# Will this change to a Trainium2 kernel pass its check?

The kernel runs 3 model parts in a row (glmedge, zamba, falcon3) on the 8 cores of one Trainium2 chip. It is written with Tile and Bass and kept as a source tree under src/, which a build step joins into one file. The check builds it, runs it in the instruction-level simulator with the race detector on, and compares the outputs with a reference. The source before the change passes.

## The change

~~~diff
--- a/src/common/kernel.py
+++ b/src/common/kernel.py
@@ -1,6 +1,7 @@
 from src.common.arena import Arena
 from src.common.consts import Consts
 from src.common.exchange import Exchange
+from src.common.pipeline import Pipeline
 from src.common.root import Root
 from src.common.stream import Stream
 from src.common.tables import Tables
@@ -16,6 +17,7 @@
         self.root = Root(self)
         self.tables = Tables(self.nc)
         self.stream = Stream(self)
+        self.pipe = Pipeline(self)
         self.loom.stream = Side(self.stream.flow(), 26000)
         self.vectors = Vectors(self)
         self.early_rank = self.nc.gpsimd.partition_id()
--- /dev/null
+++ b/src/common/pipeline.py
@@ -0,0 +1,27 @@
+class Pipeline:
+    def __init__(self, k):
+        self.k, self.nc, self.turn = k, k.nc, 0
+        self.filled, self.by_act, self.by_dve = (k.tc.alloc_semaphore(f"pipe_{name}") for name in ("filled", "by_act", "by_dve"))
+    def piece(self, products, used, evacuate=None):
+        self.turn += 1
+        done = {}
+        with self.k.tc.tile_critical(name=f"pipe_{self.turn}", done=done) as section:
+            for bank, stationary, moving, first, last in products:
+                matmul = self.nc.tensor.matmul(bank, stationary, moving, start=first, stop=last)
+            matmul.then_inc(self.filled, 1)
+            done[self.filled, 1] = used
+            if evacuate:
+                done |= evacuate()
+        self.k.stream.mark = section.name
+    def act(self, emit):
+        self.nc.scalar.wait_ge(self.filled, 1)
+        emit().then_inc(self.by_act, 1)
+    def dve(self, emit, after_act=0):
+        self.nc.vector.wait_ge(self.filled, 1)
+        if after_act:
+            self.nc.vector.wait_ge(self.by_act, after_act)
+        emit().then_inc(self.by_dve, 1)
+    def copy_out(self, on_dve, out, bank, finished):
+        (self.dve if on_dve else self.act)(lambda: (self.nc.vector.tensor_copy if on_dve else self.nc.scalar.copy)(out, bank))
+        return {(self.by_dve if on_dve else self.by_act, 1): finished}
+
--- a/src/common/stream.py
+++ b/src/common/stream.py
@@ -23,7 +23,7 @@
         _, tile, pieces, run = self.queue.popleft()
         section = self.load(tile, *pieces, run=run)
         if self.mark:
-            self.k.tc.add_manual_dep(section, self.mark.ins.name, BEHIND, reason="the stream follows PE")
+            self.k.tc.add_manual_dep(section, self.mark, BEHIND, reason="the stream follows PE")
         return sum(dst.nbytes() for dst, _ in pieces)
     def flow(self):
         while True:
@@ -51,6 +51,8 @@
     def __getitem__(self, at):
         n, columns = at if isinstance(at, tuple) else (at, slice(None))
         return self.tiles[n // self.each][:, n % self.each, columns]
+    def tiles_of(self, first, last):
+        return self.tiles[first // self.each : -(-last // self.each)]
 def in_turn(*each):
     for loads in zip(*each):
         yield from loads
--- a/src/common/tables.py
+++ b/src/common/tables.py
@@ -3,17 +3,17 @@
 class Tables:
     def __init__(self, nc):
         self.nc, self.loaded = nc, None
-    def _use(self, name):
+    def use(self, name):
         if self.loaded != name:
             self.nc.scalar.preload_act_table_set(name)
             self.loaded = name
     def exp(self, out, in_, **how):
-        self._use(LOG_EXP)
+        self.use(LOG_EXP)
         self.nc.scalar.activation(out, in_, ACT.Exp, **how)
     def log(self, out, in_, **how):
-        self._use(LOG_EXP)
+        self.use(LOG_EXP)
         self.nc.scalar.activation(out, in_, ACT.Ln, **how)
     def silu(self, out, in_, **how):
-        self._use(SILU)
+        self.use(SILU)
         self.nc.scalar.activation(out, in_, ACT.Silu, **how)
 
--- a/src/glmedge/mlp.py
+++ b/src/glmedge/mlp.py
@@ -1,30 +1,43 @@
 from src.common.exchange import sums
 from src.common.norms import rstd_of_parts
 from src.common.residual import PARTIAL
+from src.common.tables import SILU as SILU_SET
 from src.common.transposes import turn
-from src.common.types import ALU, BF16, CORES, KT, OWN, P, TILES, WIDTH
+from src.common.types import ACT, ALU, BF16, CORES, KT, OWN, P, TILES, WIDTH
 from src.glmedge.config import EPS, HIDDEN
 from src.glmedge.plan import FACTORS, HID, HID_T, SILU
 HALF, BLOCKS = HIDDEN // 2, HIDDEN // P
+EACH = 4
 def factor(k, g, i):
     yield k.exchange.left(("b", i))
     g.factor[i] = g.stat(i, place=FACTORS)
     rstd_of_parts(k, g.factor[i][:], sums(k.exchange.b[i][:]), WIDTH, EPS)
 def gate_up(k, g, i, halves):
-    nc = k.nc
-    banks = [[k.arena.main(2 * half + n, "gate_up") for n in range(2)] for half in halves]
-    for n in range(KT):
-        x = k.exchange.operand(i, n)
-        for half, bank in zip(halves, banks):
-            at = slice(half * HALF, half * HALF + HALF)
-            for to, w in zip(bank, (g.gate, g.up)):
-                k.stream.mark = nc.tensor.matmul(to[:, :HALF], x, w[n, at], start=n == 0, stop=n == KT - 1)
-        yield 2 * HALF * len(halves)
-    for half, (gate, up) in zip(halves, banks):
-        silu = k.arena.tile(SILU, [P, HALF], BF16, "silu", half)
-        k.tables.silu(silu[:], gate[:, :HALF], scale=g.factor[i][:])
-        hid = g.hid[i, half] = k.arena.tile(HID, [P, HALF], BF16, "hid", half)
-        nc.vector.scalar_tensor_tensor(hid[:], up[:, :HALF], g.factor[i][:], silu[:], ALU.mult, ALU.mult)
+    nc, pipe, factor = k.nc, k.pipe, g.factor[i]
+    banks = {half: [k.arena.main(2 * half + n, "gate_up") for n in range(2)] for half in halves}
+    silu = {half: k.arena.tile(SILU, [P, HALF], BF16, "silu", half) for half in halves}
+    for half in halves:
+        g.hid[i, half] = k.arena.tile(HID, [P, HALF], BF16, "hid", half)
+    def evacuate():
+        for count, half in enumerate(halves, 1):
+            gate, up = banks[half]
+            pipe.act(lambda: nc.scalar.activation(silu[half][:], gate[:, :HALF], ACT.Silu, scale=factor[:]))
+            out = g.hid[i, half][:]
+            pipe.dve(lambda: nc.vector.scalar_tensor_tensor(out, up[:, :HALF], factor[:], silu[half][:], ALU.mult, ALU.mult), after_act=count)
+        finished = [factor, *(t for half in halves for t in (*banks[half], silu[half], g.hid[i, half]))]
+        return {(pipe.by_act, len(halves)): [], (pipe.by_dve, len(halves)): finished}
+    for first in range(0, KT, EACH):
+        products = [
+            (bank[:, :HALF], k.exchange.operand(i, n), w[n, slice(half * HALF, half * HALF + HALF)], n == 0, n == KT - 1)
+            for n in range(first, first + EACH) for half in halves for bank, w in zip(banks[half], (g.gate, g.up))
+        ]
+        used = [k.exchange.b[i], *(t for w in (g.gate, g.up) for t in w.tiles_of(first, first + EACH))]
+        if first + EACH < KT:
+            pipe.piece(products, used + [bank for half in halves for bank in banks[half]])
+        else:
+            k.tables.use(SILU_SET)
+            pipe.piece(products, used, evacuate)
+        yield 2 * HALF * len(halves) * EACH
 def turn_hidden(k, g, i, half):
     if half == 0:
         g.hid_t[i] = k.arena.tile(HID_T, [P, BLOCKS, P], BF16, "hid_t", i)
@@ -34,15 +47,14 @@
     (k.nc.scalar.copy if half else k.nc.vector.tensor_copy)(to, bank[:, : BLOCKS // 2, :])
     yield HALF
 def down(k, g, i):
-    nc = k.nc
+    pipe, hid_t = k.pipe, g.hid_t[i]
     partial = k.arena.tile(PARTIAL, [P, CORES, OWN + 2], BF16, "partial", i)
     for c in range(4):
         bank = k.arena.main(2 + c % 2 if c < 2 or i == TILES - 1 else c % 2, "down")
-        for m in range(BLOCKS):
-            w = g.down[m, slice(512 * c, 512 * c + 512)]
-            k.stream.mark = nc.tensor.matmul(bank[:], g.hid_t[i][:, m, :], w, start=m == 0, stop=m == BLOCKS - 1)
-            yield 512
-        copy = nc.vector.tensor_copy if c % 2 else nc.scalar.copy
-        copy(partial[:, 2 * c : 2 * c + 2, :OWN], bank[:].rearrange("p (s c) -> p s c", s=2))
+        out = partial[:, 2 * c : 2 * c + 2, :OWN]
+        products = [(bank[:], hid_t[:, m, :], g.down[m, slice(512 * c, 512 * c + 512)], m == 0, m == BLOCKS - 1) for m in range(BLOCKS)]
+        evacuate = lambda: pipe.copy_out(c % 2, out, bank[:].rearrange("p (s c) -> p s c", s=2), [bank, partial])
+        pipe.piece(products, [hid_t, *g.down.tiles], evacuate)
+        yield 512 * BLOCKS
     k.exchange.scatter(("a", i), k.exchange.a[i][:, :, :OWN], partial[:, :, :OWN])
 
--- a/src/glmedge/qkv.py
+++ b/src/glmedge/qkv.py
@@ -7,7 +7,7 @@
         x = k.exchange.operand(i, n)
         for at, w in ((slice(0, 256), g.wq), (slice(256, 384), g.wk), (slice(384, 512), g.wv)):
             first, last = n == 0 and at.start == 0, n == KT - 1 and at.stop == 512
-            k.stream.mark = nc.tensor.matmul(bank[:, at], x, w[n], start=first, stop=last, skip_group_check=True)
+            k.stream.mark = nc.tensor.matmul(bank[:, at], x, w[n], start=first, stop=last, skip_group_check=True).ins.name
         yield 512
     g.qk[i] = k.arena.tile(QK, [P, 384], F32, "qk", i)
     nc.scalar.activation(g.qk[i][:], bank[:, :384], ACT.Copy, scale=g.factor[i][:])
--- a/src/glmedge/wo.py
+++ b/src/glmedge/wo.py
@@ -5,7 +5,7 @@
     bank = k.arena.wide("wo") if side else k.arena.pair("wo")[0]
     for n in range(KT):
         mixed = k.exchange.a[i][:, n // 2, n % 2 * P : n % 2 * P + P]
-        k.stream.mark = nc.tensor.matmul(bank[:, :OWN], mixed, g.wo[n], start=n == 0, stop=n == KT - 1)
+        k.stream.mark = nc.tensor.matmul(bank[:, :OWN], mixed, g.wo[n], start=n == 0, stop=n == KT - 1).ins.name
         if not side:
             yield OWN
     rounded = k.arena.tile(ROUNDED, [P, OWN], BF16, "x1_bf16", i)
--- a/src/zamba/inproj.py
+++ b/src/zamba/inproj.py
@@ -27,10 +27,10 @@
     bank = z.u_bank[i][1]
     z.steps[i] = bank[:, P : P + HEADS]
     for n in range(KT):
-        k.stream.mark = nc.tensor.matmul(z.steps[i], k.exchange.operand(i, n), z.wdt[:, n, :], start=n == 0, stop=n == KT - 1)
+        k.stream.mark = nc.tensor.matmul(z.steps[i], k.exchange.operand(i, n), z.wdt[:, n, :], start=n == 0, stop=n == KT - 1).ins.name
         yield 50
     for n in range(KT):
-        k.stream.mark = nc.tensor.matmul(bank[:, :P], z.wbc[:, n, :], k.exchange.operand(i, n), start=n == 0, stop=n == KT - 1)
+        k.stream.mark = nc.tensor.matmul(bank[:, :P], z.wbc[:, n, :], k.exchange.operand(i, n), start=n == 0, stop=n == KT - 1).ins.name
         yield P
     to_tokens(k, z, i, z.row[i], slice(TILES_U - 1, TILES_U))
 def project_values(k, z, i, tiles):
@@ -39,7 +39,7 @@
         for n in range(KT):
             w = z.wval[n, m * P : m * P + P]
             to = bank[:, m * P : m * P + P]
-            k.stream.mark = k.nc.tensor.matmul(to, w, k.exchange.operand(i, n), start=n == 0, stop=n == KT - 1)
+            k.stream.mark = k.nc.tensor.matmul(to, w, k.exchange.operand(i, n), start=n == 0, stop=n == KT - 1).ins.name
             yield P
     if m == TILES_U - 2:
         to_tokens(k, z, i, z.row[i], slice(0, TILES_U - 1))
@@ -47,7 +47,7 @@
     bank = k.arena.main(2, "z")
     for n in range(KT):
         to = bank[:, :CHANNELS]
-        k.stream.mark = k.nc.tensor.matmul(to, k.exchange.operand(i, n), z.wz[n], start=n == 0, stop=n == KT - 1)
+        k.stream.mark = k.nc.tensor.matmul(to, k.exchange.operand(i, n), z.wz[n], start=n == 0, stop=n == KT - 1).ins.name
         yield CHANNELS
     z.silu_z[i] = k.arena.tile(SILU_Z, [P, CHANNELS], BF16, "silu_z", i)
     k.tables.silu(z.silu_z[i][:], bank[:, :CHANNELS], scale=z.factor[i][:])
--- a/src/zamba/out.py
+++ b/src/zamba/out.py
@@ -20,7 +20,7 @@
         bank, copy = k.arena.main(2 + c % 2, "zout"), (nc.vector.tensor_copy if c % 2 else nc.scalar.copy)
         for m in range(4):
             w = z.wo[m, slice(512 * c, 512 * c + 512)]
-            k.stream.mark = nc.tensor.matmul(bank[:], mix_t[:, m, :], w, start=m == 0, stop=m == 3)
+            k.stream.mark = nc.tensor.matmul(bank[:], mix_t[:, m, :], w, start=m == 0, stop=m == 3).ins.name
             yield 512
         copy(partial[:, 2 * c : 2 * c + 2, :OWN], bank[:].rearrange("p (s c) -> p s c", s=2))
     k.exchange.scatter(("a", i), k.exchange.a[i][:], partial[:])
~~~

## Review

The change adds manual semaphores and tile_critical sections to the MLP. The question here is which docs pages describe tile_critical, its done map and add_manual_dep.

~~~text
$ grep -rnE 'tile_critical|critical section|add_manual_dep|done=' docs
(library or docs, not printed)
~~~

The docs grep pointed to 02-tile.md, lines 118 to 179. The question is what 02-tile.md lines 116 to 182 say a section with done= orders and leaves to the kernel.

~~~text
$ cat -n docs/trainium-docs/programming-models/02-tile.md | sed -n '116,184p'
(library or docs, not printed)
~~~

Lines 116 to 182 of 02-tile.md showed that with done= Tile orders a body instruction behind earlier uses of the tensors that it accesses, adds a listed semaphore's entry count to each wait_ge of the body on it, and leaves order inside the body and true values to the kernel. The hazards are silu and hid allocated earlier than before, unlisted tensors and manual waits. The question is how src/common/arena.py places and names tiles.

~~~text
$ cat -n src/common/arena.py | sed -n '1,70p'
1	from typing import NamedTuple
2	from concourse.bass import MemoryType
3	from src.common.types import BF16, F32, P
4	REGIONS = {
5	    "gate_up": 49152,
6	    "down": 24576,
7	    "qkv": 16384,
8	    "wo": 8192,
9	    "zin": 37120,
10	    "ring_a": 3 * 4128,
11	    "ring_b": 3 * 4128,
12	    "small_x": 1024,
13	    "const": 4288,
14	    "resid": 6784,
15	    "partial": 2 * 4128,
16	    "temp_a": 9216,
17	    "temp_b": 23072,
18	}
19	BANK = 2048
20	class Place(NamedTuple):
21	    region: str
22	    offset: int
23	    size: int = 0
24	    copies: int = 1
25	    def at(self, i):
26	        return START[self.region] + self.offset + (i % self.copies) * self.size
27	def starts():
28	    at, out = 0, {}
29	    for name, size in REGIONS.items():
30	        assert size % 32 == 0, name
31	        out[name] = at
32	        at += size
33	    return out
34	START = starts()
35	class Arena:
36	    MAIN, SIDE, SINGLE = (0, 2), (4,), (6, 7)
37	    def __init__(self, tc, stack):
38	        self.sbuf = stack.enter_context(tc.sbuf_pool(name="arena", bufs=1))
39	        self.psum = stack.enter_context(tc.psum_pool(name="banks", bufs=1))
40	        self.turn = {self.MAIN: 0, self.SIDE: 0, self.SINGLE: 0}
41	    def tile(self, place, shape, dtype, name, i=0):
42	        width = 4 if dtype == F32 else 2
43	        for n in shape[1:]:
44	            width *= n
45	        end = place.offset + (place.size * place.copies if place.size else width)
46	        assert end <= REGIONS[place.region] and (not place.size or width <= place.size), (name, end, width)
47	        return self.sbuf.tile(list(shape), dtype, name=f"{name}_{i}", offset=place.at(i))
48	    def _banks(self, name, slots, size, dtype):
49	        self.turn[slots] += 1
50	        at = slots[(self.turn[slots] - 1) % len(slots)] * BANK
51	        return self.psum.tile([P, size // (4 if dtype == F32 else 2)], dtype, name=name, offset=at)
52	    def pair(self, name):
53	        self.turn[self.MAIN] += 1
54	        at = self.MAIN[(self.turn[self.MAIN] - 1) % len(self.MAIN)]
55	        return [self.psum.tile([P, 512], F32, name=f"{name}_{n}", offset=(at + n) * BANK) for n in range(2)]
56	    def main(self, n, name):
57	        return self.psum.tile([P, 512], F32, name=name, offset=n * BANK)
58	    def wide(self, name):
59	        return self._banks(name, self.SIDE, 2 * BANK, F32)
60	    def single(self, name, dtype=F32):
61	        return self._banks(name, self.SINGLE, BANK, dtype)
~~~

arena.py showed fixed offsets: tile() at Place.at(i), main(n) at bank n times 2048, with i modulo copies. The question is where src/glmedge places silu, hid, hid_t, factor and the weights, so that the earlier allocation can be compared with the other occupants.

~~~text
$ grep -rnE 'Place\(' src
src/common/arena.py:20:class Place(NamedTuple):
src/common/stream.py:39:            at = Place(place.region, place.offset + first * columns * 2)
src/common/consts.py:4:AT = {name: Place("const", 256 * i) for i, name in enumerate(("ident", "upto", "after", "ones", "hide"))}
src/common/consts.py:5:EPSILONS = Place("const", 256 * len(AT))
src/common/vectors.py:4:RAW, TURNED, ROW, SPREAD = Place("const", 1344), Place("const", 1600), Place("const", 1728), Place("const", 2304)
src/common/vectors.py:5:PAIRS_RAW, PAIRS = Place("const", 4160), Place("const", 4192)
src/common/exchange.py:4:RING_A, RING_B = Place("ring_a", 0, 4128, 3), Place("ring_b", 0, 4128, 3)
src/common/exchange.py:5:SMALL = Place("small_x", 0)
src/common/residual.py:6:X1, ROUNDED, X2, X3 = Place("resid", 0, 1024, TILES), Place("resid", 3072, 512, TILES), Place("resid", 3072), Place("resid", 0)
src/common/residual.py:7:SENT, JUNK = Place("resid", 4608, 544, TILES), Place("resid", 6240)
src/common/residual.py:8:PARTIAL, TOTAL = Place("partial", 0, 4128, 2), Place("temp_a", 8192)
src/zamba/plan.py:6:WZ, WVAL, WBC, WDT, WO = Place("zin", 0), Place("zin", 16384), Place("zin", 32768), Place("zin", 36864), Place("qkv", 0)
src/zamba/plan.py:7:SKIP = Place("const", 3936)
src/zamba/plan.py:8:U, INTER, TAPS_D, SKIP_D = (Place("temp_b", at) for at in (0, 3872, 14592, 19712))
src/zamba/plan.py:9:VAL_T, GATED = Place("temp_b", 4896), Place("temp_b", 4896)
src/zamba/plan.py:10:PUT, GET = Place("temp_b", 5920, 256, TILES), Place("temp_b", 6688)
src/zamba/plan.py:11:VAL_DT, MIX_T, DECAYED = Place("temp_b", 6944), Place("temp_b", 6944), Place("temp_b", 7968, 1024, 2)
src/zamba/plan.py:12:STEPS, FADE, CROSS = Place("temp_b", 10016), Place("temp_b", 10016), Place("temp_b", 12064)
src/zamba/plan.py:13:FACTOR_ROW, DIAGONAL, DECAYS = Place("temp_b", 12832, 512, 2), Place("temp_b", 13856), Place("temp_b", 14368)
src/zamba/plan.py:14:SILU_Z, SMALL, STATS = Place("temp_b", 20736, 1024, 2), Place("temp_b", 22784, 32, 5), Place("temp_b", 14464, 32, 4)
src/glmedge/plan.py:6:WQ, WK, WV = Place("qkv", 0), Place("qkv", 8192), Place("qkv", 12288)
src/glmedge/plan.py:7:WO, GATE, UP, DOWN = Place("wo", 0), Place("gate_up", 0), Place("gate_up", 24576), Place("down", 0)
src/glmedge/plan.py:8:X, X_OWN = Place("down", 0, 4096, TILES), Place("zin", 32768)
src/glmedge/plan.py:9:COS, SIN, GAIN, GAIN_RAW = (Place("const", at) for at in (3456, 3648, 3840, 3904))
src/glmedge/plan.py:10:STATS, FACTORS = Place("temp_b", 14080, 32, 16), Place("const", 4064, 32, TILES)
src/glmedge/plan.py:11:QK, TURNED_QK, BY_COS, BY_SIN = (Place("temp_b", at) for at in (0, 1536, 2304, 3072))
src/glmedge/plan.py:12:V, K_T, Q_T = Place("temp_b", 3840, 256, TILES), Place("temp_b", 4608), Place("temp_b", 5376, 512, 2)
src/glmedge/plan.py:13:PROBS, PROBS_T, MIXED = Place("temp_b", 6400, 1536, 2), Place("temp_b", 9472, 1536, 2), Place("temp_b", 12544, 512, TILES)
src/glmedge/plan.py:14:SILU, HID, HID_T = Place("temp_a", 0, 768, 2), Place("temp_a", 1536, 768, 2), Place("temp_a", 3072, 1536, 2)
src/falcon3/plan.py:5:WQ, WK, WV, WO = Place("gate_up", 0), Place("gate_up", 16384), Place("gate_up", 24576), Place("gate_up", 32768)
src/falcon3/plan.py:6:VALUES, KEYS_T = Place("down", 0), (Place("wo", 0), Place("down", 16384))
src/falcon3/plan.py:7:SEL, SEL_X, BY_ROW = Place("const", 3968), Place("const", 4000), Place("const", 4224)
src/falcon3/plan.py:8:KEYS = Place("temp_b", 0, 2048, 4), Place("temp_a", 0, 2048, 4)
src/falcon3/plan.py:9:BY_COS, BY_SIN, TURNED, V_NEW, PART = (Place("temp_a", at) for at in (0, 1024, 2048, 2560, 0))
src/falcon3/plan.py:10:Q_SPREAD, SCORES, PROBS = Place("temp_a", 4096), Place("temp_a", 4096), Place("temp_a", 5152)
src/falcon3/plan.py:11:X_T, OUT = Place("temp_a", 6144), Place("temp_a", 6144)
src/falcon3/plan.py:13:    Place("temp_a", at) for at in (7168, 7296, 7360, 7424, 7488, 7616, 7680, 7712, 5696)
src/falcon3/plan.py:15:ROWS_T, SENT = Place("temp_a", 7840), Place("temp_a", 3072)
src/falcon3/plan.py:52:            tile = self.tile(Place(VALUES.region, VALUES.offset + first * 1024), [P, 4, 2 * HEAD], BF16, f"values{first}")
~~~

SILU and HID lie in temp_a at 0 and 1536, 768 bytes each with 2 copies. The question here is where gate_up, turn_hidden, down and factor are called.

~~~text
$ grep -rnE 'gate_up|turn_hidden|down\(|factor\(|k\.loom|Side\(|stream\.need|k\.tables|tables\.' src
src/schedule.py:16:    loom, due = k.loom, k.exchange.due
src/schedule.py:20:        norm = Side(prologue.first_norm(k, g, i + 1) if i < 2 else iter(()))
src/schedule.py:26:        attend.append(Side(attention.attend(k, g, i)))
src/schedule.py:31:    norm = Side(wo.second_norm(k, g, 0))
src/schedule.py:35:    norm = Side(wo.second_norm(k, g, 1))
src/schedule.py:41:        yield from mlp.factor(k, g, 2)
src/schedule.py:42:    return Side(last_tile())
src/schedule.py:44:    loom = k.loom
src/schedule.py:45:    first, second = Side(mlp.factor(k, g, 0)), Side(mlp.factor(k, g, 1))
src/schedule.py:47:    k.stream.need("gate and up")
src/schedule.py:48:    loom.weave(mlp.gate_up(k, g, 0, (0, 1)), second, last)
src/schedule.py:54:    sides, keys_0 = [], Side(keys.turn_keys(k, f, 0), 8000)
src/schedule.py:57:            loom.weave(mlp.gate_up(k, g, i + 1, (0,)), keys_0, *sides)
src/schedule.py:62:            k.stream.need("states")
src/schedule.py:64:        k.stream.need("down")
src/schedule.py:65:        loom.weave(mlp.turn_hidden(k, g, i, 0))
src/schedule.py:66:        loom.weave(mlp.turn_hidden(k, g, i, 1))
src/schedule.py:67:        loom.weave(mlp.down(k, g, i), *sides)
src/schedule.py:68:        sides.append(Side(finished(k, g, z, i), 3000 if i < 2 else 0))
src/schedule.py:70:            loom.weave(mlp.gate_up(k, g, i + 1, (1,)), keys_0, *sides)
src/schedule.py:83:    loom = k.loom
src/schedule.py:84:    turned = Side(keys.turn_keys(k, f, 1))
src/schedule.py:98:        first = Side(chain.decays_and_links(k, z, i))
src/schedule.py:99:        k.stream.need("values")
src/schedule.py:103:            k.stream.need("out")
src/schedule.py:105:            ends.append(Side(first_output() if i == 1 else zamba_finish.finish(k, z, i - 1, g.x2[i - 1])))
src/schedule.py:108:        before = Side(chain.values_and_mix(k, z, i))
src/schedule.py:109:        k.stream.need("gate")
src/schedule.py:115:    ends.append(Side(zamba_finish.finish(k, z, 2, g.x2[2])))
src/common/arena.py:5:    "gate_up": 49152,
src/common/softmax.py:8:        k.tables.exp(probs[:, h], scores[:, h], bias=top[:, h : h + 1], scale=scale, accum_out=total[:, h : h + 1])
src/common/norms.py:6:    k.tables.log(out, total, scale=1.0 / width, bias=k.consts.epsilon(eps)[:rows])
src/common/norms.py:7:    k.tables.exp(out, out, scale=-0.5)
src/common/kernel.py:19:        self.loom.stream = Side(self.stream.flow(), 26000)
src/zamba/inproj.py:53:    k.tables.silu(z.silu_z[i][:], bank[:, :CHANNELS], scale=z.factor[i][:])
src/zamba/decay.py:9:    k.tables.exp(e[:], e[:], scale=-1.0)
src/zamba/decay.py:10:    k.tables.log(e[:], e[:], bias=1.0)
src/zamba/decay.py:29:    k.tables.exp(fade[:].rearrange("p h t -> p (h t)"), bank[:])
src/zamba/decay.py:31:    k.tables.exp(decays[:].rearrange("p n h -> p (n h)"), sums[:, : 3 * HEADS])
src/zamba/plan.py:46:        k.tables.exp(self.rate, self.rate)
(57 lines in all)
~~~

schedule.py lines 45 to 70 call the MLP generators. The question is the exact order of gate_up, turn_hidden, down, factor and the sides beside them.

~~~text
$ cat -n src/schedule.py | sed -n '12,82p'
12	    g.load_rest()
13	    for layer in (g, z, f):
14	        layer.load_vectors()
15	def attention_part(k, g):
16	    loom, due = k.loom, k.exchange.due
17	    loom.weave(prologue.first_norm(k, g, 0))
18	    attend = []
19	    for i in range(3):
20	        norm = Side(prologue.first_norm(k, g, i + 1) if i < 2 else iter(()))
21	        loom.weave(qkv.project(k, g, i), norm, *attend)
22	        drain(norm)
23	        if i == 0:
24	            g.load_own()
25	            k.vectors.load()
26	        attend.append(Side(attention.attend(k, g, i)))
27	    loom.until(lambda: attend[1].done, *attend)
28	    loom.reach(due["a", 0], *attend)
29	    k.vectors.turn()
30	    loom.weave(wo.attention_out(k, g, 0), attend[2])
31	    norm = Side(wo.second_norm(k, g, 0))
32	    loom.until(lambda: norm.done, norm, attend[2])
33	    loom.reach(due["a", 1], attend[2])
34	    loom.weave(wo.attention_out(k, g, 1), attend[2])
35	    norm = Side(wo.second_norm(k, g, 1))
36	    loom.until(lambda: norm.done and attend[2].done, norm, attend[2])
37	    def last_tile():
38	        yield k.exchange.left(("a", 2))
39	        yield from wo.attention_out(k, g, 2, side=True)
40	        yield from wo.second_norm(k, g, 2)
41	        yield from mlp.factor(k, g, 2)
42	    return Side(last_tile())
43	def mlp_part(k, g, z, f, last):
44	    loom = k.loom
45	    first, second = Side(mlp.factor(k, g, 0)), Side(mlp.factor(k, g, 1))
46	    loom.until(lambda: first.done, first, last)
47	    k.stream.need("gate and up")
48	    loom.weave(mlp.gate_up(k, g, 0, (0, 1)), second, last)
49	    k.read_rank()
50	    z.load_weights()
51	    loom.until(lambda: last.done and second.done, second, last)
52	    z.make_constants()
53	    f.make_constants()
54	    sides, keys_0 = [], Side(keys.turn_keys(k, f, 0), 8000)
55	    for i in range(3):
56	        if i < 2:
57	            loom.weave(mlp.gate_up(k, g, i + 1, (0,)), keys_0, *sides)
58	        else:
59	            drain(keys_0)
60	            z.start()
61	            loom.until(lambda: 0 in z.row, *sides)
62	            k.stream.need("states")
63	            loom.weave(inproj.project_steps_and_states(k, z, 0), *sides)
64	        k.stream.need("down")
65	        loom.weave(mlp.turn_hidden(k, g, i, 0))
66	        loom.weave(mlp.turn_hidden(k, g, i, 1))
67	        loom.weave(mlp.down(k, g, i), *sides)
68	        sides.append(Side(finished(k, g, z, i), 3000 if i < 2 else 0))
69	        if i < 2:
70	            loom.weave(mlp.gate_up(k, g, i + 1, (1,)), keys_0, *sides)
71	    return sides
72	def finished(k, g, z, i):
73	    end = glmedge_finish.finish(k, g, i)
74	    while i not in g.x2:
75	        yield next(end)
76	    after = next(end, 0)
77	    yield k.exchange.left(("b", i)) + (8000, 9000, 5000)[i]
78	    yield from inproj.factors(k, z, i)
79	    if after:
80	        yield 1000
81	        yield from end
82	def zamba_part(k, g, z, f, sides):
~~~

schedule.py lines 57 and 65 showed gate_up(i+1, (0,)) traced before turn_hidden(i, 0), while hid for half 0 has one place for every i: a first hazard, since the new section writes hid inside the body with the matmuls. The question is whether src/ pins engine order or priorities anywhere.

~~~text
$ grep -rnE 'manual_schedule|issue_after|no_sync_barrier|priority|TileContext|def weave|def until|def reach|strict_bb|tc\.' src
src/schedule.py:119:    with k.tc.manual_schedule(engines=ENGINES):
src/common/arena.py:38:        self.sbuf = stack.enter_context(tc.sbuf_pool(name="arena", bufs=1))
src/common/arena.py:39:        self.psum = stack.enter_context(tc.psum_pool(name="banks", bufs=1))
src/common/stream.py:11:        self.ring = [k.tc.alloc_semaphore(f"stream_{n}") for n in range(DEPTH)]
src/common/stream.py:16:        with self.k.tc.tile_critical(name=f"load_{self.turn}", done={(sem, 16 * len(pieces)): [tile]}) as section:
src/common/stream.py:26:            self.k.tc.add_manual_dep(section, self.mark.ins.name, BEHIND, reason="the stream follows PE")
src/common/weave.py:24:    def weave(self, main, *sides):
src/common/weave.py:29:    def until(self, ready, *sides):
src/common/weave.py:32:    def reach(self, time, *sides):
src/common/root.py:20:        for arm in self.k.tc.SwitchCoreId([mybir.EngineType.Pool], n=NODE):
src/common/root.py:33:        for arm in self.k.tc.SwitchCoreId([mybir.EngineType.SP], n=NODE):
src/common/exchange.py:15:        nc = tc.nc
src/common/exchange.py:23:        self.cc = stack.enter_context(tc.collective(replica_groups=GROUP, shared_outs=into, sems=LANES))
src/common/kernel.py:11:        self.tc, self.nc, self.ins, self.outs = tc, tc.nc, ins, outs
~~~

schedule.py line 119 opens manual_schedule with ENGINES; the list also shows the add_manual_dep of stream.py line 26, which places stream loads behind PE. The question here is where ENGINES is defined in src/, and with it where hid, temp_a, g.factor and the MLP weights are used.

~~~text
$ grep -rnE 'ENGINES|\.hid\b|hid_t|g\.factor|SILU\b|temp_a|Weight\(|g\.gate|g\.up|g\.down' src
src/schedule.py:9:ENGINES = {getattr(mybir.EngineType, name) for name in ("PE", "Activation", "DVE", "Pool", "SP")}
src/schedule.py:119:    with k.tc.manual_schedule(engines=ENGINES):
src/common/arena.py:16:    "temp_a": 9216,
src/common/tables.py:2:LOG_EXP, SILU = "natural_log_exp_and_others", "silu_and_others"
src/common/tables.py:17:        self._use(SILU)
src/common/residual.py:8:PARTIAL, TOTAL = Place("partial", 0, 4128, 2), Place("temp_a", 8192)
src/zamba/plan.py:65:        self.wz, self.wval = (Weight(k, at, name, WIDTH, CHANNELS, 2, "pair") for at, name in ((WZ, "wz"), (WVAL, "wval")))
src/zamba/plan.py:77:        self.wo = Weight(k, WO, "zwo", CHANNELS, WIDTH, 1)
src/glmedge/prologue.py:26:    total = g.factor[i] = g.stat(i)
src/glmedge/mlp.py:7:from src.glmedge.plan import FACTORS, HID, HID_T, SILU
src/glmedge/mlp.py:11:    g.factor[i] = g.stat(i, place=FACTORS)
src/glmedge/mlp.py:12:    rstd_of_parts(k, g.factor[i][:], sums(k.exchange.b[i][:]), WIDTH, EPS)
src/glmedge/mlp.py:20:            for to, w in zip(bank, (g.gate, g.up)):
src/glmedge/mlp.py:24:        silu = k.arena.tile(SILU, [P, HALF], BF16, "silu", half)
src/glmedge/mlp.py:25:        k.tables.silu(silu[:], gate[:, :HALF], scale=g.factor[i][:])
src/glmedge/mlp.py:26:        hid = g.hid[i, half] = k.arena.tile(HID, [P, HALF], BF16, "hid", half)
src/glmedge/mlp.py:27:        nc.vector.scalar_tensor_tensor(hid[:], up[:, :HALF], g.factor[i][:], silu[:], ALU.mult, ALU.mult)
src/glmedge/mlp.py:30:        g.hid_t[i] = k.arena.tile(HID_T, [P, BLOCKS, P], BF16, "hid_t", i)
src/glmedge/mlp.py:31:    bank = k.arena.single("hid_t", BF16)[:].rearrange("p (n f) -> p n f", n=8)
src/glmedge/mlp.py:32:    turn(k.nc, k.consts, bank, [g.hid[i, half][:, m * P : m * P + P] for m in range(BLOCKS // 2)])
src/glmedge/mlp.py:33:    to = g.hid_t[i][:, half * BLOCKS // 2 : (half + 1) * BLOCKS // 2, :]
src/glmedge/mlp.py:42:            w = g.down[m, slice(512 * c, 512 * c + 512)]
src/glmedge/mlp.py:43:            k.stream.mark = nc.tensor.matmul(bank[:], g.hid_t[i][:, m, :], w, start=m == 0, stop=m == BLOCKS - 1)
src/glmedge/plan.py:14:SILU, HID, HID_T = Place("temp_a", 0, 768, 2), Place("temp_a", 1536, 768, 2), Place("temp_a", 3072, 1536, 2)
src/glmedge/plan.py:22:        self.wq, self.wk, self.wv = (Weight(k, at, name, WIDTH, n, 8, "run") for at, name, n in ((WQ, "wq", 256), (WK, "wk", P), (WV, "wv", P)))
src/glmedge/plan.py:23:        self.wo = Weight(k, WO, "wo", WIDTH, OWN, 8)
src/glmedge/plan.py:24:        self.gate, self.up = (Weight(k, at, name, WIDTH, HIDDEN, 2, "pair") for at, name in ((GATE, "gate"), (UP, "up")))
src/glmedge/plan.py:25:        self.down = Weight(k, DOWN, "down", HIDDEN, WIDTH, 1)
src/glmedge/plan.py:28:        self.v, self.x1, self.factor, self.qk, self.hid, self.hid_t = {}, {}, {}, {}, {}, {}
src/glmedge/qkv.py:13:    nc.scalar.activation(g.qk[i][:], bank[:, :384], ACT.Copy, scale=g.factor[i][:])
src/glmedge/qkv.py:15:    nc.vector.tensor_scalar_mul(g.v[i][:], bank[:, 384:512], g.factor[i][:])
src/falcon3/plan.py:8:KEYS = Place("temp_b", 0, 2048, 4), Place("temp_a", 0, 2048, 4)
src/falcon3/plan.py:9:BY_COS, BY_SIN, TURNED, V_NEW, PART = (Place("temp_a", at) for at in (0, 1024, 2048, 2560, 0))
src/falcon3/plan.py:10:Q_SPREAD, SCORES, PROBS = Place("temp_a", 4096), Place("temp_a", 4096), Place("temp_a", 5152)
src/falcon3/plan.py:11:X_T, OUT = Place("temp_a", 6144), Place("temp_a", 6144)
src/falcon3/plan.py:13:    Place("temp_a", at) for at in (7168, 7296, 7360, 7424, 7488, 7616, 7680, 7712, 5696)
src/falcon3/plan.py:15:ROWS_T, SENT = Place("temp_a", 7840), Place("temp_a", 3072)
src/falcon3/plan.py:46:            Weight(k, at, f"f{name}", WIDTH, n, 2, "pair") for at, name, n in ((WQ, "wq", HEADS * HEAD), (WK, "wk", HEAD), (WV, "wv", HEAD))
src/falcon3/plan.py:56:        self.wo = Weight(k, WO, "fwo", HEADS * HEAD, WIDTH, 1)
~~~

ENGINES names PE, Activation, DVE, Pool and SP. plan.py line 24 gives gate and up tiles that each serve two values of n, so tiles_of covers the used weights. 02-tile.md pointed to its Manual schedule section at line 182, whose body was not read beyond line 184. The question here is how manual_schedule treats a tile_critical section and a tile whose bytes an earlier tile still holds.

~~~text
$ cat -n docs/trainium-docs/programming-models/02-tile.md | sed -n '182,222p'
(library or docs, not printed)
~~~

For a manual_schedule region, the page says that the compile stops when an instruction needs a pool slot and nothing frees it but an instruction written later for that engine. That puts the hid place first among the hazards. The question is whether weave in src/common/weave.py traces all of gate_up before it returns.

~~~text
$ cat -n src/common/weave.py | sed -n '1,50p'
1	COLUMNS_PER_NS = 1.5
2	class Side:
3	    def __init__(self, steps, wait=0):
4	        self.steps, self.wait, self.done = steps, wait, False
5	    def pass_time(self, ns):
6	        self.wait -= ns
7	        while not self.done and self.wait <= 0:
8	            wait = next(self.steps, None)
9	            self.done, self.wait = wait is None, wait or 0
10	    def drain(self):
11	        for _ in self.steps:
12	            pass
13	        self.done = True
14	def drain(*sides):
15	    for side in sides:
16	        side.drain()
17	class Loom:
18	    def __init__(self):
19	        self.clock, self.stream = 0, None
20	    def _pass_time(self, ns, sides):
21	        self.clock += ns
22	        for side in sides:
23	            side.pass_time(ns)
24	    def weave(self, main, *sides):
25	        for columns in main:
26	            ns = columns / COLUMNS_PER_NS
27	            self._pass_time(ns, sides)
28	            self.stream.pass_time(ns)
29	    def until(self, ready, *sides):
30	        while not ready():
31	            self._pass_time(250, sides)
32	    def reach(self, time, *sides):
33	        self.until(lambda: self.clock >= time, *sides)
~~~

weave lines 24 to 28 run main to its end, so gate_up(1, (0,)) is wholly traced, tail included, before turn_hidden(0, 0). What turn() does with the hid slices is not in the lines so far. The question here is which file defines turn, and which engine call it makes.

~~~text
$ grep -rnE 'def turn\b|def turn\(|tensor\.transpose|def operand|def left|def scatter|def read_rank|def stat\(' src
src/common/transposes.py:1:def turn(nc, consts, bank, blocks):
src/common/transposes.py:4:        nc.tensor.transpose(bank[:columns, n, :rows], block, consts.ident[:rows, :rows])
src/common/vectors.py:34:    def turn(self):
src/common/exchange.py:27:    def left(self, key):
src/common/exchange.py:36:    def scatter(self, key, dst, src):
src/common/exchange.py:38:    def operand(self, i, n):
src/common/kernel.py:22:    def read_rank(self):
src/zamba/plan.py:24:    def stat(self, n):
src/glmedge/plan.py:30:    def stat(self, n, width=1, place=STATS):
src/falcon3/qkv.py:6:def operand(k, f):
~~~

mlp.py line 32 reads hid through turn, and transposes.py line 4 shows nc.tensor.transpose, so the readers run on PE. The same list put operand at exchange.py line 38. The question here is which tile operand returns, since the change lists k.exchange.b[i] at the filled count.

~~~text
$ cat -n src/common/exchange.py | sed -n '1,50p'
1	from src.common.arena import Place
2	from src.common.types import BF16, CORES, F32, OWN, P, TILES, U16
3	ROW = OWN + 2
4	RING_A, RING_B = Place("ring_a", 0, 4128, 3), Place("ring_b", 0, 4128, 3)
5	SMALL = Place("small_x", 0)
6	GROUP = [list(range(CORES))]
7	LANES = 24
8	LATENCY = 7000
9	def sums(view):
10	    return view[..., OWN:ROW].bitcast(F32)
11	def words(view):
12	    return view.bitcast(U16)
13	class Exchange:
14	    def __init__(self, tc, arena, stack, loom):
15	        nc = tc.nc
16	        self.used, self.loom, self.due = 0, loom, {}
17	        self.a = [arena.tile(RING_A, [P, CORES, ROW], BF16, "ring_a", i) for i in range(TILES)]
18	        self.b = [arena.tile(RING_B, [P, CORES, ROW], BF16, "ring_b", i) for i in range(TILES)]
19	        self.small = arena.tile(SMALL, [P, CORES, 64], BF16, "small_x")
20	        self.staged = [nc.dram_tensor(f"staged_{i}", [P, CORES, tiles, OWN], BF16) for i, tiles in enumerate((TILES, TILES - 1))]
21	        self.staged_last = nc.dram_tensor("staged_last", [16, CORES, 2 * OWN], BF16)
22	        into = [t[:] for t in (*self.a, *self.b, self.small, *self.staged, self.staged_last)]
23	        self.cc = stack.enter_context(tc.collective(replica_groups=GROUP, shared_outs=into, sems=LANES))
24	    def lane(self):
25	        self.used += 1
26	        return self.cc.sems[self.used - 1]
27	    def left(self, key):
28	        return max(0, self.due[key] - self.loom.clock)
29	    def _send(self, key, dst, src, **how):
30	        self.due[key] = self.loom.clock + LATENCY
31	        lane = self.lane()
32	        inc = self.cc.remote_dma_broadcast_einops(words(dst), words(src), remote_sem=lane, **how)
33	        self.cc.wait_inc(lane, inc, acquire=[dst])
34	    def gather(self, key, dst, src):
35	        self._send(key, dst, src, repeat="R p f -> S p R f")
36	    def scatter(self, key, dst, src):
37	        self._send(key, dst, src, rearrange="R p S f -> S p R f")
38	    def operand(self, i, n):
39	        return self.b[i][:, n // 2, n % 2 * P : n % 2 * P + P]
~~~

exchange.py line 39 shows operand returns a view of b[i], the tile the change lists; a lost release of that operand is closed. How a section stands in engine order was not printed; that one point stays open. The question is whether the build can order the section of gate_up(1, (0,)) against the transposes of turn_hidden(0, 0).

## Verdict

1. The change puts the matmuls, the ACT silu and the DVE product of each last gate_up piece into one tile_critical section, so the hid write shares a section with PE work.
2. HID (plan.py line 14) has two copies, keyed by half: hid[0, 0] and hid[1, 0] share bytes.
3. schedule.py line 57 traces gate_up(1, (0,)) wholly (weave.py lines 24 to 28) before turn_hidden(0, 0) at line 65, whose PE transposes (transposes.py line 4) read hid[0, 0].
4. Before, the DVE product of gate_up(1, (0,)) was an instruction of its own: it needed the bytes that those transposes read, and PE could go on to them after the matmuls.
5. Now the section needs bytes that later PE transposes free. schedule.py lines 9 and 119 fix the written order on PE, so the transposes stand behind the section. For a manual_schedule region, the page says that the compile stops when an instruction needs a pool slot and nothing frees it but an instruction written later for that engine. If a section is scheduled as one unit, which is likely but was not printed, the build finds a cycle.
6. Released operand: closed, exchange.py line 39 reads b[i], which is listed. Weights: closed, each gate or up tile serves two values of n (plan.py line 24), and tiles_of covers each piece. Missing factor: closed by schedule.py lines 46 and 51.
7. Semaphore counts: within the change's lines each semaphore has one incrementing engine; 02-tile.md line 157 says that Tile adds a listed semaphore's entry count to each wait_ge of the body on it.

Forecast: deadlock.

## The check

~~~text
tile_stack_glmedge_zamba_falcon3.py: 48 modules, 1550 lines
E   concourse.bass_interp.DeadlockException: Deadlock detected!
E   Tile hid_0_985 (needed by I-3957, InstRemoteWaitInc from src/common/pipeline.py:8) is waiting for a slot of tag 'offset=182080 bytes=768 bufs=1 align_bytes=32' of pool 'arena' (bufs=1); all of that tag's slots are held by hid_0_804.
E   If the tiles on a line above must be live at the same time, raise bufs= for their tag or give some of them another tag.
E   If tiles on the same bytes must be live at the same time, give one of them other bytes, for example with offset= or a larger ring window.
Core 0 deadlocked waiting for tile slot hid_0_985 (space=SB, bytes=98304, tag=Some("offset=182080 bytes=768 bufs=1 align_bytes=32_arena_95")) in I-3957
(cores stuck: [0]; every core's waits and its program are in check.log)
1 failed
~~~

## Finding the cause

The build stopped as forecast: hid_0_985 needs the slot at offset 182080 that hid_0_804 holds, for the section at pipeline.py line 8. A second half-0 place may cure it; temp_a has bytes 6144 to 8192 beyond HID_T in glmedge. The question is which temp_a places src/falcon3/plan.py names there.

~~~text
$ cat -n src/falcon3/plan.py | sed -n '1,80p'
1	from src.common.arena import Place
2	from src.common.stream import Weight
3	from src.common.types import ALU, BF16, P, WIDTH
4	from src.falcon3.config import BATCH, FIRST, HEAD, HEADS, NAME, STEP
5	WQ, WK, WV, WO = Place("gate_up", 0), Place("gate_up", 16384), Place("gate_up", 24576), Place("gate_up", 32768)
6	VALUES, KEYS_T = Place("down", 0), (Place("wo", 0), Place("down", 16384))
7	SEL, SEL_X, BY_ROW = Place("const", 3968), Place("const", 4000), Place("const", 4224)
8	KEYS = Place("temp_b", 0, 2048, 4), Place("temp_a", 0, 2048, 4)
9	BY_COS, BY_SIN, TURNED, V_NEW, PART = (Place("temp_a", at) for at in (0, 1024, 2048, 2560, 0))
10	Q_SPREAD, SCORES, PROBS = Place("temp_a", 4096), Place("temp_a", 4096), Place("temp_a", 5152)
11	X_T, OUT = Place("temp_a", 6144), Place("temp_a", 6144)
12	Q_T, K_NEW, DIAGONAL, P_NEW, MIX_T, FACTOR, STATS, SQUARES, PROBS_T = (
13	    Place("temp_a", at) for at in (7168, 7296, 7360, 7424, 7488, 7616, 7680, 7712, 5696)
14	)
15	ROWS_T, SENT = Place("temp_a", 7840), Place("temp_a", 3072)
16	class Falcon3:
17	    def __init__(self, k):
18	        self.k, self.w, self.keys = k, k.of(NAME), {}
19	    def tile(self, place, shape, dtype, name):
20	        return self.k.arena.tile(place, shape, dtype, name)
21	    def load_vectors(self):
22	        w, v = self.w, self.k.vectors
23	        v.pair("g_a_falcon", w["g_a"])
24	        for name in ("cos", "sin"):
25	            v.spread(name, w[name][0, :])
26	    def make_constants(self):
27	        nc = self.k.nc
28	        self.cos, self.sin = self.k.vectors.on_all("cos"), self.k.vectors.on_all("sin")
29	        nc.vector.memset(self.cos[96:, :], 1.0)
30	        nc.vector.memset(self.sin[96:, :], 0.0)
31	        self.by_row = self.tile(BY_ROW, [P, HEADS, 4, 4], BF16, "by_row")
32	        self.sel, self.sel_x = self.tile(SEL, [P, 4, 4], BF16, "sel"), self.tile(SEL_X, [P, 2, BATCH], BF16, "sel_x")
33	        self._ones(self.by_row, [[-16, HEADS], [-36, 4], [-1, 4]], 0)
34	        self._ones(self.sel, [[-36, 4], [-1, 4]], 0)
35	        self._ones(self.sel, [[-36, 4], [-1, 4]], -16, clear=False)
36	        self._ones(self.sel_x, [[-STEP * BATCH, 2], [-STEP, BATCH]], -FIRST)
37	    def _ones(self, tile, pattern, base, clear=True):
38	        if clear:
39	            self.k.nc.vector.memset(tile[:], 0.0)
40	        self.k.nc.gpsimd.affine_select(
41	            out=tile[:], in_=tile[:], compare_op=ALU.not_equal, fill=1.0, base=base, pattern=pattern, channel_multiplier=1
42	        )
43	    def load_weights(self):
44	        k, w = self.k, self.w
45	        self.wq, self.wk, self.wv = (
46	            Weight(k, at, f"f{name}", WIDTH, n, 2, "pair") for at, name, n in ((WQ, "wq", HEADS * HEAD), (WK, "wk", HEAD), (WV, "wv", HEAD))
47	        )
48	        for weight, name in ((self.wq, "w_q"), (self.wk, "w_k"), (self.wv, "w_v")):
49	            weight.add("falcon3 qkv", w[name])
50	        self.values = []
51	        for first in range(0, BATCH, 4):
52	            tile = self.tile(Place(VALUES.region, VALUES.offset + first * 1024), [P, 4, 2 * HEAD], BF16, f"values{first}")
53	            source = self.cached("v_past", slice(first, first + 4))
54	            k.stream.add("falcon3 values", tile, *((tile[:, b, :], source[:, b, :]) for b in range(4)))
55	            self.values.append(tile)
56	        self.wo = Weight(k, WO, "fwo", HEADS * HEAD, WIDTH, 1)
57	        self.wo.add("falcon3 out", w["w_o"])
58	    def cached(self, name, batches):
59	        return self.w[name][batches].rearrange("b o (p n) e -> p b (o n e)", p=P)
~~~

plan.py of falcon3 lists KEYS second place over temp_a 0 to 8192 and X_T, Q_T and others at 6144 and above; load_weights does not load the keys. The question is which file allocates and loads KEYS, and who else in src/ names temp_a places at 6144 or above.

~~~text
$ grep -rnE 'KEYS\b|load_keys|X_T\b|TOTAL\b|\bOUT\b|Q_T\b|K_NEW|turn_keys' src
src/schedule.py:54:    sides, keys_0 = [], Side(keys.turn_keys(k, f, 0), 8000)
src/schedule.py:84:    turned = Side(keys.turn_keys(k, f, 1))
src/common/residual.py:8:PARTIAL, TOTAL = Place("partial", 0, 4128, 2), Place("temp_a", 8192)
src/common/residual.py:15:    total = k.arena.tile(TOTAL, [P, OWN], F32, "total")
src/zamba/plan.py:11:VAL_DT, MIX_T, DECAYED = Place("temp_b", 6944), Place("temp_b", 6944), Place("temp_b", 7968, 1024, 2)
src/zamba/out.py:6:from src.zamba.plan import MIX_T
src/zamba/out.py:12:    mix_t = z.mix_t[i] = k.arena.tile(MIX_T, [P, 4, P], BF16, "mix_t", i)
src/glmedge/rope.py:4:from src.glmedge.plan import BY_COS, BY_SIN, Q_T, TURNED_QK
src/glmedge/rope.py:26:    q_t = k.arena.tile(Q_T, [P, 2, P], BF16, "q_t", i)
src/glmedge/plan.py:12:V, K_T, Q_T = Place("temp_b", 3840, 256, TILES), Place("temp_b", 4608), Place("temp_b", 5376, 512, 2)
src/falcon3/mix.py:4:from src.falcon3.plan import DIAGONAL, MIX_T, P_NEW, PROBS_T, STATS
src/falcon3/mix.py:36:    mix_t = f.tile(MIX_T, [P, 2, ROWS], BF16, "fmix_t")
src/falcon3/rope.py:4:from src.falcon3.plan import BY_COS, BY_SIN, K_NEW, Q_SPREAD, Q_T, TURNED, V_NEW
src/falcon3/rope.py:27:    q_t = f.tile(Q_T, [P, 2, HEADS, BATCH], BF16, "fq_t")
src/falcon3/rope.py:29:    k_new = f.tile(K_NEW, [P, 2, BATCH], BF16, "k_new")
src/falcon3/plan.py:8:KEYS = Place("temp_b", 0, 2048, 4), Place("temp_a", 0, 2048, 4)
src/falcon3/plan.py:11:X_T, OUT = Place("temp_a", 6144), Place("temp_a", 6144)
src/falcon3/plan.py:12:Q_T, K_NEW, DIAGONAL, P_NEW, MIX_T, FACTOR, STATS, SQUARES, PROBS_T = (
src/falcon3/finish.py:3:from src.falcon3.plan import OUT
src/falcon3/finish.py:12:    y = f.tile(OUT, [BATCH, 2 * OWN], BF16, "fout")
src/falcon3/qkv.py:4:from src.falcon3.plan import FACTOR, X_T
src/falcon3/qkv.py:12:    x_t = f.x_t = f.tile(X_T, [P, KT, GROUP], BF16, "fx_t")
src/falcon3/keys.py:4:from src.falcon3.plan import KEYS, KEYS_T
src/falcon3/keys.py:7:    raw = k.arena.tile(KEYS[half], [P, 2, 2 * HEAD], BF16, f"keys{half}", n)
src/falcon3/keys.py:12:def turn_keys(k, f, half):
~~~

The list shows KEYS used at keys.py line 7. schedule.py lines 54 and 84 start turn_keys for the halves 0 and 1. The question here is where src/falcon3/keys.py allocates and loads the keys within turn_keys, and so from which traced point the second half occupies temp_a.

~~~text
$ cat -n src/falcon3/keys.py | sed -n '1,50p'
1	from src.common.transposes import turn
2	from src.common.types import BF16, P
3	from src.falcon3.config import BATCH, CACHE, HEAD
4	from src.falcon3.plan import KEYS, KEYS_T
5	PAIRS = BATCH // 4
6	def load_pair(k, f, half, n):
7	    raw = k.arena.tile(KEYS[half], [P, 2, 2 * HEAD], BF16, f"keys{half}", n)
8	    first = 2 * (PAIRS * half + n)
9	    source = f.cached("k_past", slice(first, first + 2))
10	    k.stream.load(raw, *((raw[:, b, :], source[:, b, :]) for b in range(2)))
11	    return raw
12	def turn_keys(k, f, half):
13	    f.keys[half] = k.arena.tile(KEYS_T[half], [P, BATCH // 2, 2, CACHE], BF16, f"keys_t{half}")
14	    raw = [load_pair(k, f, half, n) for n in range(PAIRS)]
15	    yield 15000
16	    for n in range(PAIRS):
17	        yield 3000
18	        bank = k.arena.single("keys_bank", BF16)[:].rearrange("p (n f) -> p n f", n=8)
19	        turn(k.nc, k.consts, bank, [raw[n][:, b, (2 * s + e) * P : (2 * s + e + 1) * P] for b in range(2) for e in range(2) for s in range(2)])
20	        copy = k.nc.vector.tensor_copy if n % 2 else k.nc.scalar.copy
21	        copy(f.keys[half][:, 2 * n : 2 * n + 2], bank.rearrange("p (b e s) f -> p b e (s f)", b=2, e=2))
~~~

keys.py lines 7 to 14 showed KEYS[1] allocated inside turn_keys, which schedule.py line 84 starts after mlp_part, so temp_a from 6144 to 8192 has no glmedge occupant but TOTAL at 8192 above it. The question is whether four hid places, by tile parity and half, cure the cycle.

The message names hid_0_985, needed for the section of pipeline.py line 8 and held back by hid_0_804 on the same slot of 768 bytes. HID has two copies keyed by half, so hid[1, 0] takes the bytes of hid[0, 0]. schedule.py traces gate_up(1, (0,)) at line 57 and turn_hidden(0, 0) at line 65, and the PE transposes there are the readers that free hid[0, 0]. The old DVE product could wait alone while PE went on. The change's call pipe.piece(products, used, evacuate) puts that product into a section with PE matmuls, and manual_schedule keeps this section ahead of the transposes on PE. The section waits for transposes that stand behind it. Places by tile parity and half remove the wait; HID_T moves up to make room.

~~~diff
--- a/src/glmedge/mlp.py
+++ b/src/glmedge/mlp.py
@@ -17,7 +17,7 @@
     banks = {half: [k.arena.main(2 * half + n, "gate_up") for n in range(2)] for half in halves}
     silu = {half: k.arena.tile(SILU, [P, HALF], BF16, "silu", half) for half in halves}
     for half in halves:
-        g.hid[i, half] = k.arena.tile(HID, [P, HALF], BF16, "hid", half)
+        g.hid[i, half] = k.arena.tile(HID, [P, HALF], BF16, "hid", 2 * i + half)
     def evacuate():
         for count, half in enumerate(halves, 1):
             gate, up = banks[half]
--- a/src/glmedge/plan.py
+++ b/src/glmedge/plan.py
@@ -11,7 +11,7 @@
 QK, TURNED_QK, BY_COS, BY_SIN = (Place("temp_b", at) for at in (0, 1536, 2304, 3072))
 V, K_T, Q_T = Place("temp_b", 3840, 256, TILES), Place("temp_b", 4608), Place("temp_b", 5376, 512, 2)
 PROBS, PROBS_T, MIXED = Place("temp_b", 6400, 1536, 2), Place("temp_b", 9472, 1536, 2), Place("temp_b", 12544, 512, TILES)
-SILU, HID, HID_T = Place("temp_a", 0, 768, 2), Place("temp_a", 1536, 768, 2), Place("temp_a", 3072, 1536, 2)
+SILU, HID, HID_T = Place("temp_a", 0, 768, 2), Place("temp_a", 1536, 768, 4), Place("temp_a", 4608, 1536, 2)
 AT_ONCE = 16
 class Glmedge:
     def __init__(self, k):
~~~

The build should no longer find the slot cycle, since hid[1, 0] and hid[0, 0] lie 1536 bytes apart and HID_T ends at 4608 + 2 * 1536 = 7680, below TOTAL at 8192. The check likely passes; the ACT table order at the sections is the main remaining doubt.

~~~text
tile_stack_glmedge_zamba_falcon3.py: 48 modules, 1550 lines
Relative error of output 0 in the simulator: 4.297e-03
Relative error of output 1 in the simulator: 6.472e-03
Relative error of output 2 in the simulator: 7.220e-03
1 passed
~~~

The fix was run again with one part left out at a time (lines of the changed kernel):
- src/glmedge/mlp.py:20: needed; without it: E   concourse.bass_interp.DeadlockException: Deadlock detected!
- src/glmedge/plan.py:14: needed; without it: E   concourse.bass_interp.DeadlockException: Deadlock detected!

## Why

In src/glmedge/mlp.py the change moved the DVE product that writes hid into one tile_critical section with the last PE matmuls of gate_up. HID had two places keyed by half, so hid[1, 0] took the bytes of hid[0, 0], which the PE transposes of turn_hidden(0, 0) read. src/schedule.py traces these after gate_up(1, (0,)), inside a manual_schedule that lists PE. The build deadlocked: hid_0_985, needed at pipeline.py:8, where the section opens, waited for the slot held by hid_0_804. With four places and HID_T moved, the check passed; leaving out either edit deadlocked again. No run separates the shared section from the earlier allocation of hid.

In these runs, one half-0 place for consecutive tiles held with the product outside any section, failed with it in the matmuls' section traced before the transposes, and that section passed with separate places.

Read before the verdict: docs/trainium-docs/programming-models/02-tile.md:116-184, src/common/arena.py:1-70, src/schedule.py:12-82, docs/trainium-docs/programming-models/02-tile.md:182-222, src/common/weave.py:1-50, src/common/exchange.py:1-50.
